# Will this change to a Trainium2 kernel pass its check?

The kernel runs 4 model parts in a row (deberta, fastc, griffin, zamba) on the 8 cores of one Trainium2 chip. It is written with Tile and Bass and kept as a source tree under src/, which a build step joins into one file. The check builds it, runs it in the instruction-level simulator with the race detector on, and compares the outputs with a reference. The source before the change passes.

## The change

~~~diff
--- a/src/common/heads.py
+++ b/src/common/heads.py
@@ -13,7 +13,7 @@
         m, at = h // 2, E * (h % 2)
         for half in range(2):
             r = slice(4 * half, 4 * half + 4)
-            mm = nc.tensor.matmul(psum(h)[:, r, :], lhsT=qT[at : at + E, m, :], rhs=keys[at : at + E, m, r, :], start=True, stop=True)
+            mm = nc.tensor.matmul(psum(h)[:, r, :], lhsT=qT[at : at + E, m, :], rhs=keys[at : at + E, r, m, :], start=True, stop=True)
         mm.then_inc(k.scored, 1)
     def maximum(h):
         top = st[0:T, h : h + 1]
--- a/src/deberta/plan.py
+++ b/src/deberta/plan.py
@@ -1,7 +1,7 @@
 from src.common.arena import BF, F32, GA, GB, LAST, WORK
 from src.deberta.config import C, D, FF, OWN, T
 def place(k):
-    k.place_all(GA, [("keys", (128, C, 8, OWN), BF), ("values", (128, C, D), BF)])
+    k.place_all(GA, [("keys", (128, 8, C, OWN), BF), ("values", (128, C, D), BF)])
     k.place_all(GB, [(f"pos{j}", (128, 3, D), BF) for j in range(4)] + [(n, (1, D), BF) for n in ("row_bo", "row_bdown", "row_gm", "row_bm")])
     k.place_all(LAST, [("stat", (128, 64), F32), ("y0", (128, D), BF), ("vrows", (128, 128), BF), ("vrows1", (128, 128), BF), ("vrows2", (128, 128), BF)])
     end = k.place_all(WORK, OWN_TENSORS)
--- a/src/fastc/plan.py
+++ b/src/fastc/plan.py
@@ -3,7 +3,7 @@
 def place(k):
     k.place_all(LAST + 2560, [("rope", (128, 4, T), F32), ("rot", (128, 128), BF), ("fropein", (128, 2, 32), BF), ("frope4", (128, 2, 4, 32), BF)])
     k.place("f_rows", (128, 2, D), BF, LAST + 5248)
-    k.place_all(GB, [("f_keys", (128, C, 8, OWN), BF), ("f_values", (128, BLOCKS, D), BF), ("f_diag", (128, TAPS * C, 128), BF)])
+    k.place_all(GB, [("f_keys", (128, 8, C, OWN), BF), ("f_values", (128, BLOCKS, D), BF), ("f_diag", (128, TAPS * C, 128), BF)])
     k.place("y1", (128, D), BF, LAST + 256)
     end = k.place_all(WORK, OWN_TENSORS)
     assert end <= LAST, end - WORK
--- a/src/griffin/inproj.py
+++ b/src/griffin/inproj.py
@@ -3,6 +3,7 @@
 from src.griffin.load import column, in_views
 ALU = mybir.AluOpType
 ACT = mybir.ActivationFunctionType
+PIECES = (((0, 2, 0, PART), (2, 1, 0, 64)), ((2, 1, 64, PART), (3, 2, 0, PART), (5, 1, 0, 32)))
 BANKS = ((0, 1, 4, 5, 2), (3, 6, 7, 4, 5))
 def begin(k, n):
     p, a, v, g = n
@@ -11,10 +12,14 @@
     k.nc.tensor.wait_ge(k.pool, g + 2)
     return p, a, v, g + 2
 def project(k, w, bank, count, t):
-    ps = k.bank(bank)[0:count, 0:M]
-    for c in range(4):
-        h = k["g_h"][:, c, :, :].rearrange("p r t -> p (r t)")[:, t * M : t * M + M]
-        mm = k.nc.tensor.matmul(ps, lhsT=w[:, c, :], rhs=h, start=c == 0, stop=c == 3)
+    ps, at = k.bank(bank)[0:count, 0:M], 0
+    for core, some, lo, hi in PIECES[t]:
+        h = k["g_h"][:, core : core + some, :, lo:hi]
+        width = some * (hi - lo)
+        for c in range(4):
+            out = ps[:, at : at + width].rearrange("p (r t) -> p r t", r=some)
+            mm = k.nc.tensor.matmul(out, lhsT=w[:, c, :], rhs=h[:, :, c, :], start=c == 0, stop=c == 3)
+        at += width
     mm.then_inc(k.pe, 1)
     return ps
 def branches(k, n, t, ws, done):
--- a/src/griffin/plan.py
+++ b/src/griffin/plan.py
@@ -2,7 +2,7 @@
 from src.griffin.config import A, B, CH, FF, FIRST, GU, KC, M, N, PART, TAPS, UD
 def place(k):
     branches = lambda kind, t: [(f"g_{kind}a{t}", (128, 8, M), BF), (f"g_{kind}b{t}", (128, 2, M), BF)]
-    k.place_all(GA, [("g_h", (128, 4, 8, PART), BF), *branches("s", 0), *branches("s", 1), ("g_x1", (128, 8, PART), BF)])
+    k.place_all(GA, [("g_h", (128, 8, 4, PART), BF), *branches("s", 0), *branches("s", 1), ("g_x1", (128, 8, PART), BF)])
     k.place_all(GB, [*branches("u", 0), *branches("u", 1)])
     k.place_all(GB, [t for i in range(2) for t in ((f"g_x2{i}", (128, 8, M), BF), (f"g_ss8{i}", (8, M), F32))])
     k.place_all(GB + 10240, [(f"g_hid0{m}", (128, 8, M), BF) for m in range(3)])
--- a/src/schedule.py
+++ b/src/schedule.py
@@ -65,7 +65,7 @@
         n = d_qkv.values(k, n, ws, done)
         f_load.load_small(k, done)
         close(k, done, n, "ident twice rev ones ones32 half cols0 stat x16 xT qT vrows vrows2 w0 w1 w2 banks0 banks1 banks2 banks3")
-    gather(k, k["keys"][:], k["keys_own"][:], "R p m t -> S p m R t")
+    gather(k, k["keys"][:], k["keys_own"][:], "R p m t -> S p R m t")
     gather(k, k["values"][:], k["values_own"][0:96, :], "R (c i) f -> S (R i) c f", c=6)
     with section(k, "d_main") as done:
         nc.sync.wait_ge(k.scored, 1)
@@ -100,7 +100,7 @@
         names = " cols2 g_c g_diaga g_diagb z_heads z_headf z_eps z_skip z_tri z_diag ident twice ones half stat w0 w1 w2 w3 w4 w5"
         close(k, done, n, f_plan.FIRST_PART + names + " banks0 banks1 banks2 banks3")
     hold(k, past_deberta)
-    keys = send(k, k["f_keys"][:], k["f_keys_own"][:], "R p m t -> S p m R t")
+    keys = send(k, k["f_keys"][:], k["f_keys_own"][:], "R p m t -> S p R m t")
     values = send(k, k["f_values"][:], k["f_values_own"][0:96, :], "R (c i) f -> S (R i) c f", c=6)
     receive(k, keys)
     receive(k, values, hold=True)
@@ -131,7 +131,7 @@
         n = g_handover.prepare(k, n, done)
         names = " cols2 ident twice ones half stat w0 w2 w3 w7 w8 w9 w10 w11 banks0 banks1 banks2 banks3"
         close(k, done, n, f_plan.REST + names)
-    gather(k, k["g_h"][:], k["g_hs"][:], "R p c t -> S p c R t")
+    gather(k, k["g_h"][:], k["g_hs"][:], "R p c t -> S p R c t")
     scatter(k, k["g_x1"][:], k["g_xs"][:], "R p S t -> S p R t")
 def griffin(k, ws):
     nc, halves, start = k.nc, range(2), (0, 0, 0, 0)
@@ -141,6 +141,10 @@
         n = g_inproj.begin(k, n)
         for t in halves:
             n = g_inproj.branches(k, n, t, ws, done)
+        nc.sync.wait_ge(k.pe, 1)
+        z_loads = z_plan.loads(k)
+        for i in range(3, 5):
+            ws.load(28 + i, z_loads[i], done)
         close(k, done, n, "g_h g_upa g_upb g_diaga g_diagb g_sidea g_sideb w0 w5 w6 banks0 banks1 banks2 banks3")
         n = z_fold.fold_in(k, n, ws, (*z_fold.PG, *z_fold.DT))
         close(k, done, n, "cols2 w4 z_wdt")
@@ -151,10 +155,6 @@
         for t in halves:
             n = g_gates.gates(k, n if t else start, t, ws)
             n = g_gates.recur(k, n, t, done)
-        nc.sync.wait_ge(k.pe, 4)
-        z_loads = z_plan.loads(k)
-        for i in range(3, 5):
-            ws.load(28 + i, z_loads[i], done)
         names = " ".join(f"g_{x}{tile}{t}" for x in ("u", "uc") for tile in "ab" for t in halves)
         close(k, done, n, f"{names} {tiles('keep')} {tiles('ti')} {tiles('root')} {tiles('trail')} {tiles('side')} w1 g_c banks0 banks1 banks2")
     for t in halves:
@@ -174,24 +174,27 @@
             n = g_mlp.row_scales(k, n if t else start, t)
             for m in range(3):
                 n = g_mlp.hidden(k, n, t, m, ws, done)
-        nc.sync.wait_ge(k.pe, 8)
+        close(k, done, n, "g_x20 g_x21 g_ss80 g_ss81 g_rs0 g_rs1 g_gate g_gel g_c ones32 w2 w3 banks0 banks1 banks2 banks3")
+    hid = lambda t: [send(k, k[f"g_hid{t}{m}"][:], k[f"g_hid{t}{m}own"][:], "R p t -> S p R t") for m in range(3)]
+    for ticket in hid(0):
+        receive(k, ticket)
+    with section(k, "g_down0") as done:
+        n = g_mlp.down(k, start, 0, ws, done)
+        nc.scalar.preload_act_table_set("natural_log_exp_and_others")
+        close(k, done, n, "g_hid00 g_hid01 g_hid02 g_x2T0 ident w3 banks2 banks3")
+    receive(k, send(k, k["z_x"][:], k["y2T0"][:], "R p t -> S p R t"), hold=True)
+    for ticket in hid(1):
+        receive(k, ticket)
+    rows = lambda t: send(k, k["y2all"][256 * t : 256 * t + 256, :], k[f"y2rows{t}"][:], "R p j f -> S (j p) (R f)")
+    receive(k, rows(0))
+    gather(k, k["y1all"][:, :], k["y1"][4:100, :], "R p f -> S (R p) f")
+    return rows
+def zamba(k, ws, rows):
+    nc, z_loads = k.nc, z_plan.loads(k)
+    with section(k, "z_mix") as done:
+        nc.sync.wait_ge(k.pe, 1)
         for i in range(5, 7):
             ws.load(28 + i, z_loads[i], done)
-        close(k, done, n, "g_x20 g_x21 g_ss80 g_ss81 g_rs0 g_rs1 g_gate g_gel g_c ones32 w2 w3 banks0 banks1 banks2 banks3")
-    for t in halves:
-        for m in range(3):
-            gather(k, k[f"g_hid{t}{m}"][:], k[f"g_hid{t}{m}own"][:], "R p t -> S p R t")
-    with section(k, "g_down") as done:
-        for t in halves:
-            n = g_mlp.down(k, n if t else start, t, ws, done)
-        nc.scalar.preload_act_table_set("natural_log_exp_and_others")
-        names = " ".join(f"g_hid{t}{m}" for t in halves for m in range(3))
-        close(k, done, n, names + " g_x2T0 g_x2T1 ident w3 banks2 banks3")
-    receive(k, send(k, k["z_x"][:], k["y2T0"][:], "R p t -> S p R t"), hold=True)
-    return [send(k, k["y1all"][:, :], k["y1"][4:100, :], "R p f -> S (R p) f")] + [send(k, k["y2all"][256 * t : 256 * t + 256, :], k[f"y2rows{t}"][:], "R p j f -> S (j p) (R f)") for t in halves]
-def zamba(k, ws, rows):
-    with section(k, "z_mix") as done:
-        k.nc.sync.wait_ge(k.pe, 4)
         n = z_inproj.project(k, (0, 0, 0, 0), ws)
         n = z_ssd.mix(k, n, done)
         names = "z_x z_sq z_rs z_gate z_tmp z_up z_val z_put z_get z_link z_fade z_m z_ssown z_s z_diag z_tri z_skip z_headf z_eps z_wdt ones"
@@ -199,12 +202,16 @@
     for i in range(2):
         gather(k, k[f"z_v{i}"][:], k[f"z_own{i}"][:], "R p h t -> S p R h t")
     gather(k, k["z_ss"][:], k["z_ssown"][:], "R p i -> S p R i")
-    for ticket in rows:
-        receive(k, ticket)
     mine = k["y2all"][0:256, bass.ds((k.pid_sp % 4) * 256, 256)].rearrange("(j p) n -> p j n", p=128)
-    k.nc.sync.dma_start(out=k["z_res"][:], in_=mine)
-    for i in range(3):
-        store(k, i)
+    nc.sync.dma_start(out=k["z_res"][:], in_=mine)
+    for i in range(2):
+        store(k, i, slice(0, 768))
+    store(k, 2, slice(0, 256))
+    with section(k, "g_down1") as done:
+        n = g_mlp.down(k, (0, 0, 0, 0), 1, ws, done)
+        close(k, done, n, "g_hid10 g_hid11 g_hid12 g_x2T1 ident w3 banks2 banks3")
+    receive(k, rows(1))
+    store(k, 2, slice(256, 512))
     with section(k, "z_out") as done:
         n = z_fold.fold_out(k, (0, 0, 0, 0), ws)
         n = z_outproj.project(k, n, ws, done)
@@ -212,9 +219,9 @@
     for j in range(2):
         gather(k, k[f"y3all{j}"][:], k[f"y3{j}"][:], "R p n -> S p R n")
         out = k.outs[3][128 * j : 128 * j + 128, :].rearrange("p (r n) -> p r n", n=256)
-        (k.nc.sync, k.nc.scalar)[j].dma_start(out=out, in_=k[f"y3all{j}"][:])
-def store(k, i):
+        (nc.sync, nc.scalar)[j].dma_start(out=out, in_=k[f"y3all{j}"][:])
+def store(k, i, rows):
     half = k.outs[i].shape[1] // 2
     for f in (slice(0, half), slice(half, 2 * half)):
-        k.nc.sync.dma_start(out=k.outs[i][:, f], in_=k[f"y{i}all"][:, f])
+        k.nc.sync.dma_start(out=k.outs[i][rows, f], in_=k[f"y{i}all"][rows, f])
 
~~~

## Review

No result is printed yet. The change moves receives, weight loads and one down-projection across sections and permutes three gathered tensors; src/schedule.py holds most of it. This read asks which helpers and which earlier order the first part of that file sets.

~~~text
$ cat -n src/schedule.py | sed -n '1,62p'
1	from concourse import bass
2	from src.common import exchange
3	from src.common.arena import BF, Kit
4	from src.common.consts import build_consts, place_consts
5	from src.common.exchange import gather, hold, receive, scatter, send, signal
6	from src.common.section import close, section
7	from src.common.stream import Stream
8	from src.common.vectors import load_rows
9	from src.deberta import attention as d_attention
10	from src.deberta import ffn as d_ffn
11	from src.deberta import load as d_load
12	from src.deberta import plan as d_plan
13	from src.deberta import qkv as d_qkv
14	from src.fastc import attention as f_attention
15	from src.fastc import conv as f_conv
16	from src.fastc import ffn as f_ffn
17	from src.fastc import finish as f_finish
18	from src.fastc import load as f_load
19	from src.fastc import plan as f_plan
20	from src.fastc import qkv as f_qkv
21	from src.fastc.config import F1DOWN, F1UP, F2DOWN, F2UP
22	from src.griffin import gates as g_gates
23	from src.griffin import handover as g_handover
24	from src.griffin import inproj as g_inproj
25	from src.griffin import load as g_load
26	from src.griffin import mlp as g_mlp
27	from src.griffin import outproj as g_outproj
28	from src.griffin import plan as g_plan
29	from src.zamba import fold as z_fold
30	from src.zamba import inproj as z_inproj
31	from src.zamba import load as z_load
32	from src.zamba import outproj as z_outproj
33	from src.zamba import plan as z_plan
34	from src.zamba import ssd as z_ssd
35	LANDING = ["keys", "values", "f_keys", "f_values", "g_h", "g_x1", *(f"g_{x}{t}{i}" for x in "us" for t in "ab" for i in range(2)), "g_x20", "g_x21", "g_ss80", "g_ss81"]
36	LANDING += [*(f"g_hid{t}{m}" for t in range(2) for m in range(3)), "z_x", "z_v0", "z_v1", "z_ss", "y3all0", "y3all1"]
37	def run(tc, ins, outs, stack):
38	    k = Kit(tc, ins, outs, stack)
39	    place_consts(k)
40	    ws = Stream(k)
41	    d_plan.place(k)
42	    f_plan.place(k)
43	    g_plan.place(k)
44	    z_plan.place(k)
45	    for i in range(3):
46	        k.t[f"y{i}all"] = k.nc.dram_tensor(f"y{i}all", list(outs[i].shape), BF)
47	    stack.enter_context(tc.manual_schedule())
48	    with exchange.open_exchange(k, [k[n] for n in (*LANDING, "y0all", "y1all", "y2all")]):
49	        fastc(k, ws, deberta(k, ws))
50	        zamba(k, ws, griffin(k, ws))
51	def deberta(k, ws):
52	    nc, loads = k.nc, d_plan.loads(k.ins)
53	    with section(k, "d_keys") as done:
54	        ws.load(0, loads[0], done)
55	        ws.load(1, loads[1], done)
56	        k.pid_act, k.pid_sp = nc.scalar.partition_id(), nc.sync.partition_id()
57	        d_load.load_rows(k, done)
58	        d_load.load_bias(k, 0)
59	        done[(k.got[4], 48)] = [k["pos0"][:]]
60	        ws.load(2, loads[2], done)
61	        n = build_consts(k)
62	        n = d_qkv.turn_x(k, n)
~~~

Line 38 of src/schedule.py builds Kit, and line 59 takes a semaphore and a tile from it. This read asks where Kit places memory, banks and semaphores.

~~~text
$ cat -n src/common/arena.py | sed -n '1,46p'
1	from concourse import mybir
2	BF = mybir.dt.bfloat16
3	F32 = mybir.dt.float32
4	U8 = mybir.dt.uint8
5	SLOT = 9216
6	SLOTS = 12
7	RING = 0
8	CONST = RING + SLOT * SLOTS
9	GA = CONST + 4096
10	GB = GA + 24576
11	WORK = GB + 24576
12	LAST = WORK + 41312
13	END = WORK + 48896
14	class Kit:
15	    def __init__(self, tc, ins, outs, stack):
16	        self.tc, self.nc, self.ins, self.outs = tc, tc.nc, ins, outs
17	        self.base = -(-self.nc.sbuf_base // 32) * 32
18	        stack.enter_context(self.nc.sbuf_tensor("arena", [128, END], U8))
19	        self.ps = [self.nc.alloc_psum_tensor(f"banks{i}", [128, 1024], F32) for i in range(4)]
20	        self.t = {f"banks{i}": ps for i, ps in enumerate(self.ps)}
21	        self.pe, self.act, self.dve, self.pool = (tc.alloc_semaphore("count_" + n) for n in ("pe", "act", "dve", "pool"))
22	        for name in ("scored", "topped", "exped", "turned", "copied0", "copied1", "mixed", "upped", "acted"):
23	            setattr(self, name, tc.alloc_semaphore(name))
24	        self.got = [tc.alloc_semaphore(f"got{i}") for i in range(8)]
25	    def place(self, name, shape, dtype, offset):
26	        size = 4 if dtype == F32 else 2
27	        width = size
28	        for n in shape[1:]:
29	            width *= n
30	        assert offset % 32 == 0 and offset + width <= END, (name, offset, width)
31	        self.t[name] = self.nc.alloc_sbuf_tensor_at(name, list(shape), dtype, offset=self.base + offset)
32	        return self.t[name]
33	    def place_all(self, start, table):
34	        for name, shape, dtype in table:
35	            self.place(name, shape, dtype, start)
36	            width = 4 if dtype == F32 else 2
37	            for n in shape[1:]:
38	                width *= n
39	            start += -(-width // 32) * 32
40	        return start
41	    def __getitem__(self, name):
42	        return self.t[name]
43	    def bank(self, i):
44	        return self.ps[i // 2][:, (i % 2) * 512 : (i % 2) * 512 + 512]
45	    def bank16(self, i):
46	        return self.bank(i).bitcast(BF)
~~~

Line 31 of src/common/arena.py showed manual offsets for each tile that place makes, so g_hid10 to g_hid12, which now stay live through z_mix, are a first hazard. This read asks where the griffin tiles lie.

~~~text
$ cat -n src/griffin/plan.py | sed -n '1,50p'
1	from src.common.arena import BF, F32, GA, GB, LAST, WORK
2	from src.griffin.config import A, B, CH, FF, FIRST, GU, KC, M, N, PART, TAPS, UD
3	def place(k):
4	    branches = lambda kind, t: [(f"g_{kind}a{t}", (128, 8, M), BF), (f"g_{kind}b{t}", (128, 2, M), BF)]
5	    k.place_all(GA, [("g_h", (128, 4, 8, PART), BF), *branches("s", 0), *branches("s", 1), ("g_x1", (128, 8, PART), BF)])
6	    k.place_all(GB, [*branches("u", 0), *branches("u", 1)])
7	    k.place_all(GB, [t for i in range(2) for t in ((f"g_x2{i}", (128, 8, M), BF), (f"g_ss8{i}", (8, M), F32))])
8	    k.place_all(GB + 10240, [(f"g_hid0{m}", (128, 8, M), BF) for m in range(3)])
9	    k.place_all(GA, [(f"g_hid1{m}", (128, 8, M), BF) for m in range(3)])
10	    top = k.place_all(WORK + 34304, [("g_diaga", (128, TAPS, A), BF), ("g_diagb", (128, TAPS, B), BF), ("g_hs", (128, 4, PART), BF), ("g_xs", (128, 8, PART), BF), ("g_c", (128, 16), F32)])
11	    assert top <= LAST, top - WORK
12	    end = k.place_all(WORK, OWN_TENSORS)
13	    assert end <= WORK + 31744, end - WORK
14	    k.place_all(LAST - 2048, [t for i in range(2) for t in ((f"y2T{i}", (128, M), BF), (f"y2rows{i}", (128, 2, 128), BF))])
15	HALVES = [t for i in range(2) for t in ((f"g_uca{i}", (128, M), BF), (f"g_ucb{i}", (128, M), BF), (f"g_gsa{i}", (128, M), BF), (f"g_gsb{i}", (128, M), BF))]
16	HALVES += [t for i in range(2) for t in ((f"g_x2T{i}", (128, M), F32), (f"g_x2b{i}", (128, M), BF), (f"g_ssrow{i}", (1, M), F32), (f"g_rs{i}", (128, M), F32))]
17	HALVES += [(f"g_hid{i}{m}own", (128, M), BF) for i in range(2) for m in range(3)]
18	OWN_TENSORS = [
19	    ("g_upa", (128, N + 4), BF),
20	    ("g_upb", (128, N + 4), BF),
21	    ("g_sidea", (128, N), BF),
22	    ("g_sideb", (128, N), BF),
23	    *[(f"g_{x}{t}", (128, M), F32) for x in ("keep", "ti", "root") for t in "ab"],
24	    ("g_traila", (128, N), F32),
25	    ("g_trailb", (128, N), F32),
26	    ("g_sq", (128, M), BF),
27	    ("g_gate", (128, M), F32),
28	    ("g_gel", (128, M), F32),
29	    *HALVES,
30	]
31	def channel_rows(at, w, pitch):
32	    by_core = w.rearrange("(r a) n -> r a n", a=CH)
33	    out = [("a", at, pitch, by_core[:, 0:A, :])]
34	    return out + [("b", at + (8 + i) * pitch, pitch, by_core[:, A + 16 * i : A + 16 * i + 16, :]) for i in range(2)]
35	def loads(ins):
36	    w = lambda n: ins["griffin_w_" + n][:, :]
37	    out = [[("", 0, A, w("u")[:, 0:A]), ("", 8 * A, A, w("y")[:, 0:A]), ("", 16 * A, 2 * B, w("u")[:, A:CH]), ("", 16 * A + B, 2 * B, w("y")[:, A:CH])]]
38	    r, i = w("r"), w("i")
39	    at = 2 * KC * A
40	    out += [channel_rows(0, r[:, 0:A], A) + channel_rows(KC * A, i[:, 0:A], A) + channel_rows(at, r[:, A:CH], 2 * B) + channel_rows(at + B, i[:, A:CH], 2 * B)]
41	    out[0] += channel_rows(AT_O, w("o"), 128)
42	    out += [[("", 0, FF, w("mgate")), ("", 8 * FF, FF, w("mup")[0:512, :])], [("", 0, FF, w("mup")[512:1024, :]), ("", 4 * FF, 128, w("mdown"))]]
43	    return out
44	AT_O = 16 * A + 16 * B
45	def part(ws, load, at, blocks, width):
46	    return ws.slots[(FIRST + load) % len(ws.slots)][:, at : at + blocks * width].rearrange("p (c n) -> p c n", n=width)
47	def gate(ws, c):
48	    return part(ws, GU, 0, 8, FF)[:, c, :]
49	def up(ws, c):
50	    return part(ws, GU, 8 * FF, 4, FF)[:, c, :] if c < 4 else part(ws, UD, 0, 4, FF)[:, c - 4, :]
~~~

Line 33 of src/schedule.py imports the plan of zamba, and by the diff z_mix now runs before the second down-projection. This read asks which offsets the zamba tiles have.

~~~text
$ cat -n src/zamba/plan.py | sed -n '1,43p'
1	from concourse import bass
2	from src.common.arena import BF, F32, GA, GB, LAST, WORK
3	from src.zamba.config import CH, E, H, N, OWN, TAPS, TILES
4	def place(k):
5	    k.place_all(LAST + 5248 + 2048, [("z_wdt", (128, 16, H), BF), ("z_heads", (128, 3, H), BF)])
6	    k.place_all(GA + 12288, [("z_x", (128, 8, N), BF)])
7	    k.place_all(GB, [("z_v0", (128, 8, 2, N), BF), ("z_v1", (128, 8, 2, N), BF), ("z_ss", (128, 8, 2), F32)])
8	    k.place("y3all0", (128, 8, OWN), BF, GA + 12288)
9	    k.place("y3all1", (128, 8, OWN), BF, GB + 18432)
10	    k.place("z_diag", (128, TAPS * TILES, 128), BF, GA + 18432)
11	    k.place("z_tri", (128, 2, N), F32, WORK + 31744)
12	    k.place_all(WORK + 37952, [("z_skip", (128, H, E), BF), ("z_headf", (128, 3, H), F32), ("z_eps", (128, 2), F32)])
13	    end = k.place_all(WORK, OWN_TENSORS)
14	    assert end <= WORK + 28736, end - WORK
15	    k.place("z_m", (128, H, 384), BF, WORK)
16	OWN_TENSORS = [
17	    ("z_sq", (128, 8, N), BF),
18	    ("z_rs", (128, N), F32),
19	    ("z_gate", (128, H, N), BF),
20	    ("z_tmp", (128, H, N), F32),
21	    ("z_up", (128, TILES, N + 4), BF),
22	    ("z_val", (128, 2, CH), BF),
23	    ("z_put", (128, N), BF),
24	    ("z_get", (128, N), BF),
25	    ("z_link", (128, 384), F32),
26	    ("z_fade", (128, 2, 384), F32),
27	    ("z_own0", (128, 2, N), BF),
28	    ("z_own1", (128, 2, N), BF),
29	    ("z_ssown", (128, 2), F32),
30	    ("z_s", (128, 96), F32),
31	    ("y30", (128, OWN), BF),
32	    ("y31", (128, OWN), BF),
33	    ("z_res", (128, 2, OWN), BF),
34	]
35	def group_columns(pid):
36	    return 4096 + (pid // 4) * 128, 4352 + (pid // 4) * 128
37	def loads(k):
38	    w = lambda n: k.ins["zamba_w_" + n]
39	    pid = k.pid_sp
40	    out = [[("", i * 16 * 128, 128, w("u")[:, bass.ds(at, 128)]) for i, at in enumerate(group_columns(pid))]]
41	    u, z = w("u")[:, bass.ds(pid * CH, CH)], w("z")[:, :]
42	    out += [[("", 0, CH, a[1024 * j : 1024 * j + 1024, :])] for a in (u, z) for j in range(2)]
43	    return out + [[("", 0, OWN, w("o")[2048 * j : 2048 * j + 2048, :])] for j in range(2)]
~~~

The diff shows down called for both halves with counts chained; the change starts each half at zero counts. Line 26 of src/schedule.py imports it from src/griffin/mlp.py. This read asks what down waits for, increments, reads and writes.

~~~text
$ cat -n src/griffin/mlp.py | sed -n '1,60p'
1	from concourse import mybir
2	from src.griffin.config import D, FF, M, UD
3	from src.griffin.plan import gate, part, up
4	ALU = mybir.AluOpType
5	ACT = mybir.ActivationFunctionType
6	def row_scales(k, n, t):
7	    p, a, v, g = n
8	    nc, rs, ps = k.nc, k[f"g_rs{t}"][:], k.bank(6 + t)[:, 0:M]
9	    nc.scalar.preload_act_table_set("natural_log_exp_and_others")
10	    nc.tensor.matmul(ps, lhsT=k["ones32"][0:8, :], rhs=k[f"g_ss8{t}"][:], start=True, stop=True).then_inc(k.pe, 1)
11	    nc.scalar.wait_ge(k.pe, p + 1)
12	    nc.scalar.activation(out=rs, in_=ps, func=ACT.Ln, scale=1.0 / D, bias=k["g_c"][:, 8:9]).then_inc(k.act, 1)
13	    nc.scalar.wait_ge(k.act, a + 1)
14	    nc.scalar.activation(out=rs, in_=rs, func=ACT.Exp, scale=-0.5).then_inc(k.act, 1)
15	    nc.scalar.preload_act_table(ACT.Gelu_apprx_tanh)
16	    nc.vector.wait_ge(k.act, a + 2)
17	    return p + 1, a + 2, v, g
18	def hidden(k, n, t, m, ws, done):
19	    p, a, v, g = n
20	    nc, at, rs = k.nc, 2 * m, k[f"g_rs{t}"][:]
21	    ps = [k.bank(at + j)[:, 0:M] for j in range(2)]
22	    if t:
23	        nc.tensor.wait_ge(k.dve, v - 6)
24	    for j, w in enumerate((gate, up)):
25	        for c in range(8):
26	            mm = nc.tensor.matmul(ps[j], lhsT=w(ws, c)[:, m * 128 : m * 128 + 128], rhs=k[f"g_x2{t}"][:, c, :], start=c == 0, stop=c == 7)
27	        mm.then_inc(k.pe, 1)
28	    nc.vector.wait_ge(k.pe, p + 1)
29	    nc.vector.wait_ge(k.dve, v)
30	    nc.vector.tensor_tensor(out=k["g_gate"][:], in0=ps[0], in1=rs, op=ALU.mult).then_inc(k.dve, 1)
31	    nc.scalar.wait_ge(k.dve, v + 1)
32	    nc.scalar.activation(out=k["g_gel"][:], in_=k["g_gate"][:], func=ACT.Gelu_apprx_tanh).then_inc(k.act, 1)
33	    nc.vector.wait_ge(k.act, a + 1)
34	    nc.vector.tensor_tensor(out=k["g_gate"][:], in0=k["g_gel"][:], in1=rs, op=ALU.mult).then_inc(k.dve, 1)
35	    nc.vector.wait_ge(k.dve, v + 2)
36	    nc.vector.wait_ge(k.pe, p + 2)
37	    own = k[f"g_hid{t}{m}own"][:]
38	    nc.vector.tensor_tensor(out=own, in0=k["g_gate"][:], in1=ps[1], op=ALU.mult).then_inc(k.dve, 1)
39	    done[(k.dve, v + 3)] = [own]
40	    return p + 2, a + 1, v + 3, g
41	def down(k, n, t, ws, done):
42	    p, a, v, g = n
43	    nc, w, ps = k.nc, part(ws, UD, 4 * FF, 24, 128), k.bank(6 + t)[:, 0:M]
44	    for m in range(3):
45	        for r in range(8):
46	            mm = nc.tensor.matmul(ps, lhsT=w[:, 3 * r + m, :], rhs=k[f"g_hid{t}{m}"][:, r, :], start=m == r == 0, stop=m == 2 and r == 7)
47	    mm.then_inc(k.pe, 1)
48	    y2T, rows = k[f"y2T{t}"], k.bank16(4 + t)[:, 0:M]
49	    nc.vector.wait_ge(k.pe, p + 1)
50	    nc.vector.tensor_tensor(out=y2T[:], in0=ps, in1=k[f"g_x2T{t}"][:], op=ALU.add).then_inc(k.dve, 1)
51	    nc.tensor.wait_ge(k.dve, v + 1)
52	    for j in range(2):
53	        mm = nc.tensor.transpose(rows[:, j * 128 : j * 128 + 128], y2T[:, j * 128 : j * 128 + 128], k["ident"][:])
54	    mm.then_inc(k.pe, 1)
55	    nc.scalar.wait_ge(k.pe, p + 2)
56	    nc.scalar.copy(out=k[f"y2rows{t}"][:], in_=rows.rearrange("p (j f) -> p j f", f=128)).then_inc(k.act, 1)
57	    done[(k.act, a + 1)] = [k[f"y2rows{t}"][:]]
58	    done.setdefault((k.dve, v + 1), []).append(y2T[:])
59	    done.setdefault((k.pe, p + 2), []).append(y2T[:])
60	    return p + 2, a + 1, v + 1, g
~~~

Line 50 of src/griffin/mlp.py reads g_x2T, so g_x2T1 stays live past z_mix and the z_res write. This read asks for the zamba sizes.

~~~text
$ cat -n src/zamba/config.py | sed -n '1,13p'
1	N = 256
2	D = 2048
3	F = 1024
4	H = 4
5	E = 128
6	CH = H * E
7	TAPS = 4
8	OWN = 256
9	EPS = 1e-5
10	FIRST = 28
11	WPG, WU, WZ, WO = 0, 1, 3, 5
12	TILES = 6
13	COLS = dict(g_a=35, g_o=51, taps=83, put=99, get=103)
~~~

The plan of griffin placed g_x2T1 in HALVES behind tiles sized by M and N. This read asks for M, N and the load indices that fix that offset and the weight slot of down.

~~~text
$ cat -n src/griffin/config.py | sed -n '1,14p'
1	N = 512
2	M = N // 2
3	D = 1024
4	A = 128
5	B = 32
6	CH = A + B
7	KC = 10
8	TAPS = 4
9	FF = 384
10	EPS = 1e-6
11	FIRST = 24
12	WUY, WRI, GU, UD = 0, 1, 2, 3
13	PART = 96
14	COLS = dict(g_a=0, g_m=8, b_y=16, b_u=17, rate=18, b_r=19, b_i=20, b_o=21, b_yb=22, b_ub=23, rateb=24, b_rb=25, b_ib=26, taps=27, tapsb=31)
~~~

g_x2T1 covers WORK+24640 to 25664 and z_res WORK+25568 to 26592: 96 bytes shared. They raise the question of which failure is reported. This search asks what the pages in docs say on manual schedules, allocation at an offset and reads of replaced data.

~~~text
$ grep -rnE 'manual_schedule|tile_critical|alloc_sbuf_tensor_at|stale|overlap|uninit|race detector' docs
(library or docs, not printed)
~~~

The results pointed to programming-models/02-tile.md, its part on critical sections, via docs/SKILL.md line 168. This search asks which lines there cover overlapping tensors, liveness, done, and reads of replaced data.

~~~text
$ grep -rnE 'alloc_sbuf_tensor_at|same bytes|done=|tile_critical|another tensor|not live|overlap|overwrit|dead' docs/trainium-docs/programming-models/02-tile.md
(library or docs, not printed)
~~~

The search pointed to 02-tile.md lines 118 to 160, in its part on critical sections. This read asks how accesses to tensors on shared bytes around a section are ordered.

~~~text
$ cat -n docs/trainium-docs/programming-models/02-tile.md | sed -n '118,166p'
(library or docs, not printed)
~~~

02-tile.md lines 151 to 160 showed alias ordering but no check of the data read. This asks where any library file speaks of reads of a tensor through bytes last written by an alias.

~~~text
$ grep -rnE '(last|previously|since) (been )?(written|overwritten).*(another|other|alias|different)|(another|other|different) (tensor|alloc|location|name).*(read|writ|bytes)|reads? .*(another|other|different) (tensor|alloc)|overwritten by|garbage|written_by|write_owner|owner_of' lib/concourse
(library or docs, not printed)
~~~

The library search pointed to bass_interp_rust.pyi line 462. This read asks which reads the simulator's default check refuses there.

~~~text
$ cat -n lib/concourse/bass_interp_rust.pyi | sed -n '450,475p'
(library or docs, not printed)
~~~

Lines 461 to 463 of bass_interp_rust.pyi describe a check, on by default and off where data values are not being tested: reading bytes that nothing wrote, or that a different tensor wrote last, raises. g_x2T1 is WORK+24640 to 25664, z_res WORK+25568 to 26592. The remaining question is whether the run raises on the 96 shared bytes in g_down1, or stops earlier on a point left open.

## Verdict

1. The change swaps axes of keys, f_keys and g_h, moves weight loads, and runs down for half 1 after z_mix and after the z_res DMA.
2. Swaps: in the diff heads.py line 16 reads keys and inproj.py line 17 (16 before the change) g_h; PIECES gives 192+64 and 32+192+32 columns, M=256 each.
3. g_hid1 fills GA to GA+12288; z_x starts at GA+12288 and z_diag at GA+18432, so they stay apart. z_v1 and z_ss overlap g_hid0.
4. g_x2T1: griffin's tiles before HALVES end at 16960, eight tiles of 512 at 21056, the half 0 group of 3584 at 24640; so WORK+24640 to 25664. Zamba's z_s ends at 24544, y30 at 25056, y31 at 25568; z_res is 25568 to 26592. They share 96 bytes, columns 232 to 255 of g_x2T1.
5. Before, down (mlp.py line 50) read g_x2T1 in g_down, ahead of z_res. Now the DMA fills z_res first. Outside section bodies and at their edges Tile orders accesses to these two, which place allocates under different names (02-tile.md line 154), so likely no race or cycle is reported, but the order itself is wrong. Unless its default check is off, the simulator refuses a read of bytes that a different tensor wrote last, so line 50 raises.
6. Open: the lines of fold.py and ssd.py were not read, so the moved loads of w7 to w10 are weighed as likely safe.

Forecast: bad read.

## The check

~~~text
tile_stack_deberta_fastc_griffin_zamba.py: 40 modules, 1875 lines
E   concourse.bass_interp.WorkerFailure: Worker process crashed during simulation: 1 (exit code 1), 4 (exit code 1), 5 (exit code 1), 8 (exit code 1)
E   Worker 1 raised RuntimeError: Attempt to read data for sbuf tensor timed_kernel/g_x2T1_232 (id: 145) accessed memory that's potentially conflicting with
E     - timed_kernel/z_res_275 (debug: Some(OpDebugInfo(OpDebugInfoData { op_name: None, tensorizer_id: None, filename: Some("tile_stack_deberta_fastc_griffin_zamba.py"), lineno: Some(34), bass_funcname: Some("common_arena__Kit.place"), kernel_name: Some("test_tile_stack_deberta_fastc_griffin_zamba:timed_kernel"), 
E    [len(self.mem_ids) = 189]
E   caused by RuntimeError: in instruction I-3414: OpDebugInfo(OpDebugInfoData { op_name: None, tensorizer_id: None, filename: Some("tile_stack_deberta_fastc_griffin_zamba.py"), lineno: Some(1223), bass_funcname: Some("griffin_mlp__down"), kernel_name: Some("test_tile_stack_deberta_fastc_griffin_zamba:timed_kernel"), 
E   (The other workers' errors are in this exception's `raised`, and on stderr.)
1 failed
~~~

## Finding the cause

The message answered the question: down read g_x2T1 through bytes last written as z_res. The cure likely is a free place for z_res. This search asks for each placement in src/, to settle who lies at WORK+25664 to 26688.

~~~text
$ grep -rnE 'place\(|place_all\(|WORK' src
src/griffin/plan.py:1:from src.common.arena import BF, F32, GA, GB, LAST, WORK
src/griffin/plan.py:3:def place(k):
src/griffin/plan.py:5:    k.place_all(GA, [("g_h", (128, 8, 4, PART), BF), *branches("s", 0), *branches("s", 1), ("g_x1", (128, 8, PART), BF)])
src/griffin/plan.py:6:    k.place_all(GB, [*branches("u", 0), *branches("u", 1)])
src/griffin/plan.py:7:    k.place_all(GB, [t for i in range(2) for t in ((f"g_x2{i}", (128, 8, M), BF), (f"g_ss8{i}", (8, M), F32))])
src/griffin/plan.py:8:    k.place_all(GB + 10240, [(f"g_hid0{m}", (128, 8, M), BF) for m in range(3)])
src/griffin/plan.py:9:    k.place_all(GA, [(f"g_hid1{m}", (128, 8, M), BF) for m in range(3)])
src/griffin/plan.py:10:    top = k.place_all(WORK + 34304, [("g_diaga", (128, TAPS, A), BF), ("g_diagb", (128, TAPS, B), BF), ("g_hs", (128, 4, PART), BF), ("g_xs", (128, 8, PART), BF), ("g_c", (128, 16), F32)])
src/griffin/plan.py:11:    assert top <= LAST, top - WORK
src/griffin/plan.py:12:    end = k.place_all(WORK, OWN_TENSORS)
src/griffin/plan.py:13:    assert end <= WORK + 31744, end - WORK
src/griffin/plan.py:14:    k.place_all(LAST - 2048, [t for i in range(2) for t in ((f"y2T{i}", (128, M), BF), (f"y2rows{i}", (128, 2, 128), BF))])
src/deberta/plan.py:1:from src.common.arena import BF, F32, GA, GB, LAST, WORK
src/deberta/plan.py:3:def place(k):
src/deberta/plan.py:4:    k.place_all(GA, [("keys", (128, 8, C, OWN), BF), ("values", (128, C, D), BF)])
src/deberta/plan.py:5:    k.place_all(GB, [(f"pos{j}", (128, 3, D), BF) for j in range(4)] + [(n, (1, D), BF) for n in ("row_bo", "row_bdown", "row_gm", "row_bm")])
src/deberta/plan.py:6:    k.place_all(LAST, [("stat", (128, 64), F32), ("y0", (128, D), BF), ("vrows", (128, 128), BF), ("vrows1", (128, 128), BF), ("vrows2", (128, 128), BF)])
src/deberta/plan.py:7:    end = k.place_all(WORK, OWN_TENSORS)
src/deberta/plan.py:8:    assert end <= LAST, end - WORK
src/schedule.py:41:    d_plan.place(k)
src/schedule.py:42:    f_plan.place(k)
src/schedule.py:43:    g_plan.place(k)
src/schedule.py:44:    z_plan.place(k)
src/common/arena.py:11:WORK = GB + 24576
src/common/arena.py:12:LAST = WORK + 41312
src/common/arena.py:13:END = WORK + 48896
src/common/arena.py:25:    def place(self, name, shape, dtype, offset):
src/common/arena.py:33:    def place_all(self, start, table):
src/common/arena.py:35:            self.place(name, shape, dtype, start)
src/common/stream.py:6:        self.slots = [k.place(f"w{i}", (128, SLOT // 2), BF, RING + SLOT * i) for i in range(SLOTS)]
src/common/consts.py:4:    end = k.place_all(
src/build.py:20:    return SRC.parent / (module.replace(".", "/") + ".py")
src/build.py:47:        self.prefix = "" if name == "src.main" else name.removeprefix("src.").replace(".", "_") + "__"
src/build.py:181:    def place(name):
src/build.py:186:                place(x)
src/build.py:191:            place(name)
src/build.py:195:        where.append((len(out), name.replace(".", "/") + ".py"))
src/fastc/plan.py:1:from src.common.arena import BF, F32, GB, LAST, WORK
src/fastc/plan.py:3:def place(k):
src/fastc/plan.py:4:    k.place_all(LAST + 2560, [("rope", (128, 4, T), F32), ("rot", (128, 128), BF), ("fropein", (128, 2, 32), BF), ("frope4", (128, 2, 4, 32), BF)])
(58 lines in all)
~~~

The message names g_x2T1 and z_res and worker 1. This search asks which other tensors and lines the complaints of the other workers in check.log name, so that one patch covers each of them.

~~~text
$ grep -rnE 'Attempt to read|    - timed_kernel|raised|RaceCondition|WARN|drain' check.log
33:RuntimeError: Attempt to read data for sbuf tensor timed_kernel/g_x2T1_232 (id: 145) accessed memory that's potentially conflicting with
53:RuntimeError: Attempt to read data for sbuf tensor timed_kernel/g_x2T1_232 (id: 145) accessed memory that's potentially conflicting with
73:RuntimeError: Attempt to read data for sbuf tensor timed_kernel/g_x2T1_232 (id: 145) accessed memory that's potentially conflicting with
93:RuntimeError: Attempt to read data for sbuf tensor timed_kernel/g_x2T1_232 (id: 145) accessed memory that's potentially conflicting with
110:E   Worker 1 raised RuntimeError: Attempt to read data for sbuf tensor timed_kernel/g_x2T1_232 (id: 145) accessed memory that's potentially conflicting with
111:E     - timed_kernel/z_res_275 (debug: Some(OpDebugInfo(OpDebugInfoData { op_name: None, tensorizer_id: None, filename: Some("tile_stack_deberta_fastc_griffin_zamba.py"), lineno: Some(34), bass_funcname: Some("common_arena__Kit.place"), kernel_name: Some("test_tile_stack_deberta_f
114:E   (The other workers' errors are in this exception's `raised`, and on stderr.)
~~~

The message names g_x2T1 and z_res. Bytes behind g_x2T1 belong to g_x2b1 and g_ssrow1 in griffin's plan. This search asks which lines of src/ read or write g_x2b and g_ssrow, to settle that both are finished before z_res is written.

~~~text
$ grep -rnE 'g_x2b|g_ssrow|z_res' src
src/griffin/plan.py:16:HALVES += [t for i in range(2) for t in ((f"g_x2T{i}", (128, M), F32), (f"g_x2b{i}", (128, M), BF), (f"g_ssrow{i}", (1, M), F32), (f"g_rs{i}", (128, M), F32))]
src/griffin/outproj.py:17:    for name in ("g_x2b", "g_x2T"):
src/griffin/outproj.py:22:    nc.scalar.activation(out=k["g_sq"][:], in_=k[f"g_x2b{t}"][:], func=ACT.Square).then_inc(k.act, 1)
src/griffin/outproj.py:27:    nc.scalar.copy(out=k[f"g_ssrow{t}"][:], in_=row).then_inc(k.act, 1)
src/griffin/outproj.py:28:    done[(k.dve, v + 1)] = [k[f"g_x2b{t}"][:]]
src/griffin/outproj.py:29:    done[(k.act, a + 2)] = [k[f"g_ssrow{t}"][:]]
src/schedule.py:170:        gather(k, k[f"g_x2{t}"][:], k[f"g_x2b{t}"][:], "R p t -> S p R t")
src/schedule.py:171:        gather(k, k[f"g_ss8{t}"][:], k[f"g_ssrow{t}"][:], "R p t -> S (R p) t")
src/schedule.py:206:    nc.sync.dma_start(out=k["z_res"][:], in_=mine)
src/schedule.py:218:        close(k, done, n, "z_v0 z_v1 z_ss z_s z_res half cols2 w9 w10 banks0 banks1")
src/zamba/plan.py:33:    ("z_res", (128, 2, OWN), BF),
src/zamba/outproj.py:26:        nc.vector.scalar_tensor_tensor(out=k[f"y3{i}"][:], in0=k.bank(2 * i)[:, 0:OWN], scalar=s[:, 44 + i : 45 + i], in1=k["z_res"][:, i, :], op0=ALU.mult, op1=ALU.add).then_inc(k.dve, 1)
~~~

The placements shown were cut at 40 of 58 lines; the printed lines of check.log name just g_x2T1 and z_res in the complaints, and g_x2b1 and g_ssrow1 are last used by the gathers at schedule.py lines 170 and 171. The question is whether z_res at WORK+25664 clears the failing read and the outputs match.

The message names the read of g_x2T1 in down (src/griffin/mlp.py line 50) and z_res as the tensor in conflict. griffin/plan.py puts g_x2T1 at WORK+24640 to 25664. zamba/plan.py put z_res at WORK+25568 to 26592, so they share 96 bytes. The change moved down for half 1 into g_down1, behind the dma_start that writes z_res at src/schedule.py line 206; before, g_down read g_x2T1 ahead of that write. Thus the read finds bytes last written as z_res. A place at WORK+25664 to 26688 starts where g_x2T1 ends and lies on g_x2b1 (25664 to 26176) and part of g_ssrow1 (26176 to 27200), which the gathers of src/schedule.py lines 170 and 171 send before g_mlp.

~~~diff
--- a/src/zamba/plan.py
+++ b/src/zamba/plan.py
@@ -13,6 +13,7 @@
     end = k.place_all(WORK, OWN_TENSORS)
     assert end <= WORK + 28736, end - WORK
     k.place("z_m", (128, H, 384), BF, WORK)
+    k.place("z_res", (128, 2, OWN), BF, WORK + 25664)
 OWN_TENSORS = [
     ("z_sq", (128, 8, N), BF),
     ("z_rs", (128, N), F32),
@@ -30,7 +31,6 @@
     ("z_s", (128, 96), F32),
     ("y30", (128, OWN), BF),
     ("y31", (128, OWN), BF),
-    ("z_res", (128, 2, OWN), BF),
 ]
 def group_columns(pid):
     return 4096 + (pid // 4) * 128, 4352 + (pid // 4) * 128
~~~

The read of g_x2T1 in down no longer meets bytes of z_res, so the named error goes away. The check likely passes with outputs that match the reference; a further fault in lines that were not read, such as the moved weight loads, is possible but unlikely.

~~~text
tile_stack_deberta_fastc_griffin_zamba.py: 40 modules, 1875 lines
Relative error of output 0 in the simulator: 3.781e-03
Relative error of output 1 in the simulator: 5.708e-03
Relative error of output 2 in the simulator: 8.386e-03
Relative error of output 3 in the simulator: 9.517e-03
1 passed
~~~

The fix was run again with one part left out at a time (lines of the changed kernel):
- src/zamba/plan.py:16: needed; without it: E   KeyError: 'z_res'
- src/zamba/plan.py:33: not needed, the check passes without it.

What is left of the fix, which passes:

~~~diff
--- a/src/zamba/plan.py
+++ b/src/zamba/plan.py
@@ -13,6 +13,7 @@
     end = k.place_all(WORK, OWN_TENSORS)
     assert end <= WORK + 28736, end - WORK
     k.place("z_m", (128, H, 384), BF, WORK)
+    k.place("z_res", (128, 2, OWN), BF, WORK + 25664)
 OWN_TENSORS = [
     ("z_sq", (128, 8, N), BF),
     ("z_rs", (128, N), F32),
~~~

## Why

In src/griffin/plan.py g_x2T1 lies at WORK+24640 to 25664, and in src/zamba/plan.py z_res lay at WORK+25568 to 26592, so the tiles shared 96 bytes. Before the change, down for half 1 read g_x2T1 inside g_down, ahead of the sync DMA in src/schedule.py that fills z_res. The change moved that down into g_down1, behind this DMA, so the read met bytes last written as z_res. The run stopped in griffin_mlp__down and named both tiles. One added line, which places z_res at WORK+25664, with the order of the change kept, made the check pass.

In these runs, sharing bytes held while g_x2T1 was read before z_res was written, failed once the write came first, and the later read held when z_res lay on other bytes.

Read before the verdict: src/schedule.py:1-62, src/common/arena.py:1-46, src/griffin/plan.py:1-50, src/zamba/plan.py:1-43, src/griffin/mlp.py:1-60, src/zamba/config.py:1-13, src/griffin/config.py:1-14, docs/trainium-docs/programming-models/02-tile.md:118-166, lib/concourse/bass_interp_rust.pyi:450-475.
